# Will this change to a Trainium2 kernel pass its check?

The kernel runs 3 model parts in a row (siglip, confl, internlm) on the 8 cores of one Trainium2 chip. It is written with Tile and Bass and kept as a source tree under src/, which a build step joins into one file. The check builds it, runs it in the instruction-level simulator with the race detector on, and compares the outputs with a reference. The source before the change passes.

## The change

~~~diff
--- a/src/common/attn.py
+++ b/src/common/attn.py
@@ -75,7 +75,8 @@
         (ss, 8): aps(*tensors["qk"]) + banks(e, *SCORES), (tt, 8): aps(P, e.c.ident_b) + banks(e, 2, 3),
         (mx, 8): aps(tensors["small"]) + banks(e, *SCORES), (pp, 8): aps(P, tensors["small"]) + banks(e, *SCORES),
         (ev, 8 - len(by_act)): aps(PT) + banks(e, 2, 3), (ea, len(by_act)): aps(PT) + banks(e, 2, 3),
-        (mo, 4 * len(groups)): aps(tensors["small"], *tensors["send"]) + banks(e, 4, 5, 6, 7),
+        (mo, 4 * len(groups)): aps(*tensors["send"]),
+        (mo, 4 * len(groups) + 1): aps(tensors["small"]) + banks(e, 4, 5, 6, 7),
         **tensors["fill"],
     }
     with e.tc.tile_critical(done=done):
@@ -103,4 +104,6 @@
         empty(7)
         mix(1)
         finish(1)
+        nc.vector.wait_ge(mo, 4 * len(groups))
+        nc.vector.nop().then_inc(mo, 1)
 
--- a/src/common/ffn.py
+++ b/src/common/ffn.py
@@ -36,7 +36,8 @@
         bank = [(0 if i % 2 else 5) + j for j in range(n)]
         done = {
             (pe, n): aps(w, *hid) + banks(e, *bank),
-            (dv, (n + 1) // 2): aps(piece) + banks(e, *bank[0::2]), (ac, n // 2): aps(piece) + banks(e, *bank[1::2]),
+            (dv, (n + 1) // 2): aps(piece), (ac, n // 2): aps(piece),
+            (dv, (n + 1) // 2 + 1): banks(e, *bank[0::2]), (ac, n // 2 + 1): banks(e, *bank[1::2]),
         }
         with e.tc.tile_critical(done=done):
             for j in range(n):
@@ -51,6 +52,9 @@
                     nc.vector.wait_ge(pe, j + 1)
                     nc.vector.tensor_copy(dst, src).then_inc(dv, 1)
                 m += 1
+            for engine, sem, last in ((nc.vector, dv, (n + 1) // 2), (nc.scalar, ac, n // 2)):
+                engine.wait_ge(sem, last)
+                engine.nop().then_inc(sem, 1)
         e.X.claim(f"recv{i}")
         e.X.scatter(recv[i][:], piece[:])
 def total(e, recv, scale, xb, outs, used):
--- a/src/common/norm.py
+++ b/src/common/norm.py
@@ -73,8 +73,8 @@
     mean, var = A.f32(bank[0], W), A.f32(bank[1], W)
     done = {
         (pe, 1): aps(c.ones_b, *used["x"]) + banks(e, bank[0]), (pe, 2): aps(used["sq"], c.ones_b) + banks(e, bank[1], spare),
-        (dv, 1): aps(outs[0]), (dv, 2): aps(outs[1], *used["x"]) + banks(e, bank[0]), (dv, 3): aps(c.rs),
-        (ac, 3): aps(used["sq"], c.eps, c.rs) + banks(e, bank[1]), (ac, 4): aps(c.scrap),
+        (dv, 1): aps(outs[0]), (dv, 2): aps(outs[1]), (dv, 3): aps(c.rs), (dv, 4): aps(*used["x"]) + banks(e, bank[0]),
+        (ac, 3): aps(c.rs), (ac, 4): aps(used["sq"], c.eps, c.scrap) + banks(e, bank[1]),
     }
     with e.tc.tile_critical(done=done):
         for k in range(K):
@@ -94,5 +94,7 @@
         nc.scalar.activation(c.rs[:, 0:W], var, AF.Sqrt, bias=c.eps[:, eps : eps + 1], scale=1.0 / D).then_inc(ac, 1)
         nc.vector.wait_ge(ac, 3)
         nc.vector.reciprocal(c.rs[:, 0:W], c.rs[:, 0:W]).then_inc(dv, 1)
+        nc.vector.wait_ge(dv, 3)
+        nc.vector.nop().then_inc(dv, 1)
         table(e, after).then_inc(ac, 1)
 
--- a/src/common/order.py
+++ b/src/common/order.py
@@ -19,6 +19,9 @@
         return self.n
     def at(self, n=None):
         return (self.sem, self.n if n is None else n)
+    def behind(self, engine):
+        engine.wait_ge(self.sem, self.n)
+        return self(engine.nop())
 def counts(e, *names):
     return [Count(e.sem[n]) for n in names]
 def table(e, func):
--- a/src/common/proj.py
+++ b/src/common/proj.py
@@ -48,10 +48,12 @@
         nc.vector.tensor_tensor(out[:, k0 : k0 + n, :], ps, bias[:, k0 : k0 + n].unsqueeze(2).to_broadcast([128, n, W]), OP.add)
 def back(e, src, K, W, out, bank, used):
     nc, c, A = e.nc, e.c, e.A
-    pe, ac = sems(e, "pe", "ac")
+    pe, dv, ac = sems(e, "pe", "dv", "ac")
     groups = [(k, min(8, K - k)) for k in range(0, K, 8)]
-    cut, n = K * 64, 1 + len(groups)
-    done = {(pe, len(groups)): aps(used["src"], c.ident_b) + banks(e, *bank), (ac, n): aps(used["out"]) + banks(e, *bank)}
+    cut, n = K * 64, len(groups)
+    done = {
+        (pe, len(groups)): aps(used["src"], c.ident_b) + banks(e, *bank), (dv, 1): aps(used["out"]), (ac, n): aps(used["out"]) + banks(e, *bank),
+    }
     with e.tc.tile_critical(done=done):
         for g, (k0, size) in enumerate(groups):
             ps = A.bf(bank[g], size, 128)[0:W]
@@ -61,7 +63,9 @@
             flat, first = ps.rearrange("p k f -> p (k f)"), k0 * 128
             nc.scalar.wait_ge(pe, g + 1)
             if g == 0:
-                nc.scalar.copy(out[0:W, :], flat[:, 0:cut]).then_inc(ac, 1)
+                nc.vector.wait_ge(pe, 1)
+                nc.vector.tensor_copy(out[0:W, :], flat[:, 0:cut]).then_inc(dv, 1)
+                nc.scalar.wait_ge(dv, 1)
             lo = max(first, cut)
             nc.scalar.copy(out[64 : 64 + W, lo - cut : first + size * 128 - cut], flat[:, lo - first :]).then_inc(ac, 1)
 def store(e, out, every, queue="sync"):
--- a/src/confl/last.py
+++ b/src/confl/last.py
@@ -164,11 +164,11 @@
         nc.vector.wait_ge(dv.sem, scaled)
         nc.vector.wait_ge(dv.sem, dv(nc.vector.tensor_tensor(s.cgz[:], s.cgz[:], over(rs, K, N16), OP.mult)))
         dv(nc.vector.tensor_tensor(s.yz[:], s.cgz[:], spread(vec(s, "b_out"), N16), OP.add))
-        done[dv.at()] = aps(s.xz, s.cenz, s.cgz, s.yz, c.rs, s.cols) + banks(e, 3, 4)
+        done[dv.at()] = aps(s.yz)
         done[ac.at()] = aps(s.cenz, s.sqz, c.rs, c.eps) + banks(e, 4)
         piece.empty(dv, ac, (1,))
         done[pe.at()] = aps(s.f2down, *s.hid, s.xmz, s.sqz, c.ident_b, c.ones_b) + banks(e, 0, 1, 2, 3, 4)
-        done[dv.at()] = piece.used()
+        done[dv.at()] = piece.used() + aps(s.xz, s.cenz, s.cgz, c.rs, s.cols) + banks(e, 3, 4)
         done[ac.at()] = piece.used()
     e.X.gather(s.zall[:], s.yz[:].rearrange("p m t -> p (m t)"), hold=True)
     piece.scatter()
--- a/src/internlm/attn.py
+++ b/src/internlm/attn.py
@@ -69,11 +69,11 @@
         nc.scalar.wait_ge(pe.sem, pe(part(64, B)))
         done[pe.at()] = aps(s.pb, s.vb, s.pdiag, s.PT, *s.V, c.ident_b) + banks(e, 0, 3)
         ac(nc.scalar.copy(s.mixT[:], ps.rearrange("p g b -> p (g b)")))
-        done[ac.at()] = aps(s.mixT) + banks(e, 0)
+        done[ac.at()] = aps(s.mixT)
         other.variance()
         other.out(0)
         other.out(1)
         for count, used in other.used().items():
-            done[count.at()] = used
+            done[count.at()] = used + (banks(e, 0) if count is ac else [])
     e.X.gather(s.mall[:], s.mixT[:])
 
--- a/src/schedule.py
+++ b/src/schedule.py
@@ -63,12 +63,13 @@
     cf_proj.window(e)
     cache.turn_keys(e, range(0, 2))
     sg_ffn.turned(e)
+    keep_warm(e, 5, 6)
     arrived(hold=True)
     sg_ffn.send(e)
     cf_proj.project(e)
     e.stream.after(e.cf.mixr)
+    cache.load_keys(e, range(4, 8))
     cf_load.weights_ffn2(e)
-    cache.load_keys(e, range(4, 8))
     sg_ffn.store(e)
     cf_qkv.release(e)
     conv.gate(e)
@@ -96,9 +97,10 @@
     il_qkv.qkv(e)
     il_attn.scores(e, lambda: last.sums(e))
     il_attn.mix(e, last.Norm)
-    il_out.rows(e)
+    keep_warm(e, 6, 6)
     cf_out.turned(e)
     cf_out.send(e)
+    il_out.rows(e)
     il_out.store_rows(e)
     cf_out.store(e)
     il_out.output(e)
--- a/src/siglip/qkv.py
+++ b/src/siglip/qkv.py
@@ -22,35 +22,37 @@
             if k // 2 % 2:
                 nc.scalar.wait_ge(pe.sem, pairs[k // 2])
                 emptied[k] = (ac.sem, ac(nc.scalar.activation(s.hT[:, k, :], src, AF.Identity, bias=b, scale=g)))
-                listed(ac, s.hT[:], *banks(e, k // 2))
+                listed(ac, *banks(e, k // 2))
             else:
                 nc.vector.wait_ge(pe.sem, pairs[k // 2])
                 emptied[k] = (dv.sem, dv(nc.vector.tensor_scalar(s.hT[:, k, :], src, g, b, op0=OP.mult, op1=OP.add)))
-                listed(dv, s.hT[:], *banks(e, k // 2))
-        listed(dv, s.ga[:])
-        listed(ac, *aps(s.ga, s.xn))
+                listed(dv, *banks(e, k // 2))
+        listed(dv, *aps(s.ga, s.hT))
+        listed(ac, *aps(s.ga, s.xn, s.hT), *banks(e, 5))
         nc.vector.wait_ge(pe.sem, rows)
         nc.vector.wait_ge(dv.sem, dv(nc.vector.tensor_copy(s.cols[:, 0:72], A.bf(7, 72))))
         cols = dv(nc.vector.tensor_scalar(s.cols[:, 68:70], s.cols[:, 68:70], SCALE, None, op0=OP.mult))
+        listed(dv, *aps(s.cols), *banks(e, 6))
         def part(bank, j, h, k):
             return nc.tensor.matmul(A.f32(bank, 512)[0:DH], lhsT=s.wqkv[:, j, k, h * DH : (h + 1) * DH], rhs=s.hT[:, k, :], start=k == ORDER[0], stop=k == ORDER[-1])
         for k in ORDER:
             nc.tensor.wait_ge(*emptied[k])
             q0, k0 = part(5, 0, 0, k), part(6, 1, 0, k)
         q0, k0 = pe(q0), pe(k0)
+        listed(pe, *aps(s.wqkv, s.hT, s.xn, s.rows, c.ident_b, c.ones_b), *banks(e, 0, 1, 2, 3, 4, 5, 6))
         nc.tensor.wait_ge(dv.sem, cols)
         for k in ORDER:
             q1 = part(7, 0, 1, k)
         q1 = pe(q1)
-        listed(pe, *aps(s.wqkv, s.hT, s.xn, s.rows, c.ident_b, c.ones_b), *banks(e, 0, 1, 2, 3, 4, 5, 6, 7))
+        listed(pe, *banks(e, 7))
         nc.vector.wait_ge(pe.sem, k0)
         dv(nc.vector.tensor_scalar(s.k0[0:DH, :], A.f32(6, 512)[0:DH], s.cols[0:DH, 70:71], None, op0=OP.add))
-        listed(dv, *aps(s.cols, s.k0), *banks(e, 6, 7))
+        listed(dv, s.k0[:])
         nc.scalar.wait_ge(dv.sem, cols)
         for i, (bank, at) in enumerate(((5, q0), (7, q1))):
             nc.scalar.wait_ge(pe.sem, at)
             out = (s.q0, s.q1)[i]
             ac(nc.scalar.activation(out[0:DH, :], A.f32(bank, 512)[0:DH], AF.Identity, bias=s.cols[0:DH, 68 + i : 69 + i], scale=SCALE))
-            listed(ac, *aps(out), *banks(e, bank))
-        listed(ac, s.cols[:])
+            listed(ac, out[:])
+        listed(ac, *banks(e, 7))
 
~~~

## Review

The change moves semaphore counts that release tiles and banks in siglip/qkv.py, attn.py, ffn.py, norm.py and others. Question: how does src/siglip/qkv.py use its counts, banks and tiles around the listed calls?

~~~text
$ cat -n src/siglip/qkv.py | sed -n '1,70p'
1	from concourse import mybir
2	from src.common.order import aps, banks, counts
3	from src.siglip.config import DH, K, SCALE
4	from src.siglip.norm_in import norm_in
5	OP, AF = mybir.AluOpType, mybir.ActivationFunctionType
6	ORDER = (0, 2, 1, 3, 4, 6, 5, 7, 8)
7	def head(e):
8	    nc, s, A, c = e.nc, e.sg, e.A, e.c
9	    dv, ac, po, pe = counts(e, "dv", "ac", "po", "pe")
10	    done = {}
11	    def listed(count, *tensors):
12	        done.setdefault(count.at(), []).extend(tensors)
13	    with e.tc.tile_critical(done=done):
14	        pairs = norm_in(e, dv, ac, po, pe)
15	        listed(po, *aps(c.mhalf, s.small))
16	        listed(ac, *aps(s.xin0, s.xin2, s.small))
17	        listed(dv, *aps(*s.xin, s.xn, s.small, s.ga16))
18	        rows = pe(nc.tensor.transpose(A.bf(7, 72), s.rows[0:72, :], c.ident_b[0:72, 0:72]))
19	        emptied = {}
20	        for k in ORDER:
21	            src, g, b = A.bf(k // 2, 2, 512)[:, k % 2, :], s.ga[:, 0, k : k + 1], s.ga[:, 1, k : k + 1]
22	            if k // 2 % 2:
23	                nc.scalar.wait_ge(pe.sem, pairs[k // 2])
24	                emptied[k] = (ac.sem, ac(nc.scalar.activation(s.hT[:, k, :], src, AF.Identity, bias=b, scale=g)))
25	                listed(ac, s.hT[:], *banks(e, k // 2))
26	            else:
27	                nc.vector.wait_ge(pe.sem, pairs[k // 2])
28	                emptied[k] = (dv.sem, dv(nc.vector.tensor_scalar(s.hT[:, k, :], src, g, b, op0=OP.mult, op1=OP.add)))
29	                listed(dv, s.hT[:], *banks(e, k // 2))
30	        listed(dv, s.ga[:])
31	        listed(ac, *aps(s.ga, s.xn))
32	        nc.vector.wait_ge(pe.sem, rows)
33	        nc.vector.wait_ge(dv.sem, dv(nc.vector.tensor_copy(s.cols[:, 0:72], A.bf(7, 72))))
34	        cols = dv(nc.vector.tensor_scalar(s.cols[:, 68:70], s.cols[:, 68:70], SCALE, None, op0=OP.mult))
35	        def part(bank, j, h, k):
36	            return nc.tensor.matmul(A.f32(bank, 512)[0:DH], lhsT=s.wqkv[:, j, k, h * DH : (h + 1) * DH], rhs=s.hT[:, k, :], start=k == ORDER[0], stop=k == ORDER[-1])
37	        for k in ORDER:
38	            nc.tensor.wait_ge(*emptied[k])
39	            q0, k0 = part(5, 0, 0, k), part(6, 1, 0, k)
40	        q0, k0 = pe(q0), pe(k0)
41	        nc.tensor.wait_ge(dv.sem, cols)
42	        for k in ORDER:
43	            q1 = part(7, 0, 1, k)
44	        q1 = pe(q1)
45	        listed(pe, *aps(s.wqkv, s.hT, s.xn, s.rows, c.ident_b, c.ones_b), *banks(e, 0, 1, 2, 3, 4, 5, 6, 7))
46	        nc.vector.wait_ge(pe.sem, k0)
47	        dv(nc.vector.tensor_scalar(s.k0[0:DH, :], A.f32(6, 512)[0:DH], s.cols[0:DH, 70:71], None, op0=OP.add))
48	        listed(dv, *aps(s.cols, s.k0), *banks(e, 6, 7))
49	        nc.scalar.wait_ge(dv.sem, cols)
50	        for i, (bank, at) in enumerate(((5, q0), (7, q1))):
51	            nc.scalar.wait_ge(pe.sem, at)
52	            out = (s.q0, s.q1)[i]
53	            ac(nc.scalar.activation(out[0:DH, :], A.f32(bank, 512)[0:DH], AF.Identity, bias=s.cols[0:DH, 68 + i : 69 + i], scale=SCALE))
54	            listed(ac, *aps(out), *banks(e, bank))
55	        listed(ac, s.cols[:])
~~~

The lines showed that src/siglip/qkv.py line 47 reads bank 6 and line 53 banks 5 and 7. The change lists bank 6 and cols at the cols count, bank 5 at an earlier ac count: hazard A, banks or cols reused too early. The same printed lines leave open how counts and banks are formed. Question: what do counts, Count, aps and banks in src/common/order.py do?

~~~text
$ cat -n src/common/order.py | sed -n '1,80p'
1	from concourse import mybir
2	AF = mybir.ActivationFunctionType
3	SEMS = {
4	    "pe": "PE", "ss": "PE scores", "tt": "PE turned", "pv": "PE mixes", "fp": "PE fill",
5	    "dv": "DVE", "mx": "DVE maxima", "ev": "DVE evacuations", "mo": "DVE mixes",
6	    "ac": "ACT", "pp": "ACT exponentials", "ea": "ACT evacuations", "fe": "ACT fill",
7	    "po": "Pool",
8	}
9	def allocate(tc):
10	    return {n: tc.alloc_semaphore(n) for n in SEMS}
11	def sems(e, *names):
12	    return [e.sem[n] for n in names]
13	class Count:
14	    def __init__(self, sem):
15	        self.sem, self.n = sem, 0
16	    def __call__(self, op):
17	        op.then_inc(self.sem, 1)
18	        self.n += 1
19	        return self.n
20	    def at(self, n=None):
21	        return (self.sem, self.n if n is None else n)
22	def counts(e, *names):
23	    return [Count(e.sem[n]) for n in names]
24	def table(e, func):
25	    return e.nc.scalar.activation(e.c.scrap[:, 1:2], e.c.scrap[:, 0:1], func)
26	def busy(e, bank, n):
27	    ones = e.c.ones_b
28	    for _ in range(n):
29	        op = e.nc.tensor.matmul(e.A.f32(bank, 512), lhsT=ones[:], rhs=ones[:, 0:1].to_broadcast([128, 512]), start=True, stop=True)
30	    return op
31	def keep_warm(e, bank, n):
32	    pe = e.sem["pe"]
33	    with e.tc.tile_critical(done={(pe, 1): [e.c.ones_b[:], *banks(e, bank)]}):
34	        busy(e, bank, n).then_inc(pe, 1)
35	def aps(*tensors):
36	    return [t[:] for t in tensors]
37	def banks(e, *numbers):
38	    return [e.A.bank[b][:] for b in numbers]
~~~

Count in src/common/order.py lines 13-21 numbers increments, and keep_warm releases its bank at pe 1. The printed lines do not show what follows the siglip head. Question: in which order does src/schedule.py call the steps, and what stands next to the new keep_warm and the moved load_keys?

~~~text
$ cat -n src/schedule.py | sed -n '1,80p'
1	from src.common import consts
2	from src.common.order import keep_warm
3	from src.confl import attn as cf_attn, conv, ffn as cf_ffn, last, load as cf_load, out as cf_out, proj as cf_proj, qkv as cf_qkv
4	from src.internlm import attn as il_attn, cache, load as il_load, out as il_out, qkv as il_qkv
5	from src.siglip import attn as sg_attn, ffn as sg_ffn, load as sg_load, proj as sg_proj, qkv as sg_qkv
6	def siglip(e):
7	    sg_load.first(e)
8	    e.pid_dve = e.nc.vector.partition_id()
9	    keep_warm(e, 5, 12)
10	    sg_qkv.head(e)
11	    e.pid_pool = e.nc.gpsimd.partition_id()
12	    sg_load.weights(e)
13	    cf_load.weights_ffn1(e)
14	    cf_load.rows(e)
15	    il_load.rows(e)
16	    consts.edges(e)
17	    sg_attn.attention(e)
18	    sg_proj.residual_in(e)
19	    sg_ffn.prepare(e)
20	    keep_warm(e, 6, 18)
21	    e.stream.after(e.sg.mixr)
22	    cache.load_keys(e, range(8, 16))
23	    sg_proj.project(e)
24	    cf_load.vectors(e)
25	    il_load.vectors(e)
26	    cf_load.rotary(e)
27	    cf_ffn.prepare(e, "f1", e.cf.f1up, 6)
28	    e.stream.after(e.sg.hall1)
29	    cf_load.weights_qkv(e)
30	    cache.load_values(e, range(0, 2))
31	    cf_load.diagonals(e, range(0, 1))
32	    keep_warm(e, 7, 6)
33	    sg_ffn.up(e)
34	    cf_load.diagonals(e, range(1, 2))
35	    sg_ffn.down(e)
36	    cf_qkv.prepare(e)
37	    keep_warm(e, 6, 5)
38	    e.stream.after(e.sg.recv2)
39	    cache.load_keys(e, range(0, 4))
40	    sg_ffn.total(e)
41	def confl(e):
42	    cf_ffn.norm_first(e)
43	    cf_load.diagonals(e, range(2, 5))
44	    cache.turn_keys(e, range(8, 13), by_act=True)
45	    keep_warm(e, 5, 4)
46	    e.stream.after(e.cf.hall1)
47	    cf_load.weights_out(e)
48	    il_load.angles(e)
49	    cf_ffn.first(e)
50	    cf_load.diagonals(e, range(5, 8))
51	    keep_warm(e, 6, 8)
52	    cf_ffn.total(e)
53	    cf_qkv.normed(e)
54	    cf_qkv.halo(e)
55	    cache.turn_keys(e, range(13, 16))
56	    keep_warm(e, 5, 4)
57	    e.stream.after(e.cf.hall1)
58	    cf_load.weights_pw1(e, 0)
59	    cf_load.weights_pw1(e, 1)
60	    cf_load.weights_pw2(e)
61	    cf_qkv.qkv(e)
62	    arrived = cf_attn.attention(e)
63	    cf_proj.window(e)
64	    cache.turn_keys(e, range(0, 2))
65	    sg_ffn.turned(e)
66	    arrived(hold=True)
67	    sg_ffn.send(e)
68	    cf_proj.project(e)
69	    e.stream.after(e.cf.mixr)
70	    cf_load.weights_ffn2(e)
71	    cache.load_keys(e, range(4, 8))
72	    sg_ffn.store(e)
73	    cf_qkv.release(e)
74	    conv.gate(e)
75	    il_load.weights_qkv(e)
76	    cache.load_values(e, range(2, 3))
77	    cf_ffn.prepare(e, "f2", e.cf.f2up, 0)
78	    conv.taps(e)
79	    conv.finish(e)
80	    cf_ffn.norm_second(e)
~~~

Hazard B, from the diff: in src/common/attn.py small and the banks 4 to 7 move to a count one later, behind a nop. Question: does src/common/attn.py keep its sends and its readers of small ordered?

~~~text
$ cat -n src/common/attn.py | sed -n '1,80p'
1	from concourse import mybir
2	from src.common.order import aps, banks, sems
3	OP, AF, AX = mybir.AluOpType, mybir.ActivationFunctionType, mybir.AxisListType
4	SCORES = (0, 1, 7)
5	AHEAD = len(SCORES)
6	def attention(e, q, k, v, P, PT, nm, den, send, dh, pad, windows, fill, tensors, by_act):
7	    nc, A = e.nc, e.A
8	    ss, tt, mx, pp, ev, ea, pv, mo = sems(e, "ss", "tt", "mx", "pp", "ev", "ea", "pv", "mo")
9	    fl = fill.sem
10	    width, slots = windows[0][4], P.shape[1]
11	    groups = sorted({w[0] for w in windows})
12	    per = len(windows) // len(groups)
13	    def on_act(i):
14	        return sum(t in by_act for t in range(i + 1))
15	    def emptied(i):
16	        nc.tensor.wait_ge(ev, i + 1 - on_act(i))
17	        if on_act(i):
18	            nc.tensor.wait_ge(ea, on_act(i))
19	    def scores(i):
20	        return A.f32(SCORES[i % AHEAD], 512)
21	    def score(i):
22	        h, t = divmod(i, 4)
23	        if i >= AHEAD:
24	            nc.tensor.wait_ge(pp, i - AHEAD + 1)
25	        nc.tensor.matmul(scores(i), lhsT=q[h][:, t * 128 : (t + 1) * 128], rhs=k[h], start=True, stop=True).then_inc(ss, 1)
26	    def maximum(i):
27	        nc.vector.wait_ge(ss, i + 1)
28	        nc.vector.tensor_reduce(nm[:, i : i + 1], scores(i), axis=AX.X, op=OP.max, negate=True).then_inc(mx, 1)
29	    def exponent(i):
30	        nc.scalar.wait_ge(mx, i + 1)
31	        if i >= slots:
32	            nc.scalar.wait_ge(tt, i - slots + 1)
33	        nc.scalar.activation(P[:, i % slots, :], scores(i), AF.Exp, bias=nm[:, i : i + 1]).then_inc(pp, 1)
34	    def turn(i):
35	        nc.tensor.wait_ge(pp, i + 1)
36	        if i >= 2:
37	            emptied(i - 2)
38	        pt = A.bf(2 + i % 2, 4, 128)
39	        for kt in range(4):
40	            op = nc.tensor.transpose(pt[:, kt, :], P[:, i % slots, kt * 128 : (kt + 1) * 128], e.c.ident_b[:])
41	        op.then_inc(tt, 1)
42	    def empty(i):
43	        h, t = divmod(i, 4)
44	        dst, src = PT[:, h, :, pad + t * 128 : pad + (t + 1) * 128], A.bf(2 + i % 2, 4, 128)
45	        if i in by_act:
46	            nc.scalar.wait_ge(tt, i + 1)
47	            nc.scalar.copy(dst, src).then_inc(ea, 1)
48	        else:
49	            nc.vector.wait_ge(tt, i + 1)
50	            nc.vector.tensor_copy(dst, src).then_inc(ev, 1)
51	    def mix(h):
52	        nc.tensor.wait_ge(fl, fill.v_ready)
53	        for n, (bank, part, parts, first, w) in enumerate(windows):
54	            emptied(4 * h + min(3, (first + w - 1 - pad) // 128))
55	            ps = A.f32(bank + len(groups) * h, parts, dh + 1)[0:w, part, :]
56	            for kt in range(4):
57	                op = nc.tensor.matmul(ps, lhsT=PT[:, h, kt, first : first + w], rhs=v[:, kt, h, :], start=kt == 0, stop=kt == 3)
58	            if (n + 1) % per == 0:
59	                op.then_inc(pv, 1)
60	    def finish(h):
61	        for n, bank in enumerate(groups):
62	            g = len(groups) * h + n
63	            parts = windows[n * per][2]
64	            ps, d = A.f32(bank + len(groups) * h, parts, dh + 1)[0:width], den[0:width, g * per : (g + 1) * per]
65	            nc.vector.wait_ge(pv, g + 1)
66	            nc.vector.reciprocal(d, ps[:, :, dh]).then_inc(mo, 1)
67	            nc.vector.wait_ge(mo, 2 * g + 1)
68	            rows = send(h, n)
69	            for j, (lo, hi, out) in enumerate(rows):
70	                part = d[lo:hi].unsqueeze(2).to_broadcast([hi - lo, per, dh])
71	                op = nc.vector.tensor_tensor(out, ps[lo:hi, :, 0:dh], part, OP.mult)
72	            op.then_inc(mo, 1)
73	    done = {
74	        (pv, 2 * len(groups)): aps(PT, v) + banks(e, 4, 5, 6, 7),
75	        (ss, 8): aps(*tensors["qk"]) + banks(e, *SCORES), (tt, 8): aps(P, e.c.ident_b) + banks(e, 2, 3),
76	        (mx, 8): aps(tensors["small"]) + banks(e, *SCORES), (pp, 8): aps(P, tensors["small"]) + banks(e, *SCORES),
77	        (ev, 8 - len(by_act)): aps(PT) + banks(e, 2, 3), (ea, len(by_act)): aps(PT) + banks(e, 2, 3),
78	        (mo, 4 * len(groups)): aps(tensors["small"], *tensors["send"]) + banks(e, 4, 5, 6, 7),
79	        **tensors["fill"],
80	    }
~~~

Hazard C, from the diff: in src/common/proj.py one copy of back moves from the scalar to the vector engine with its own dv count. Question: what do the lines of back do with out and the banks?

~~~text
$ cat -n src/common/proj.py | sed -n '1,80p'
1	from concourse import mybir
2	from src.common.order import aps, banks, sems, table
3	OP, AF = mybir.AluOpType, mybir.ActivationFunctionType
4	def project(e, K, W, w, xb, out, copy, bank, used, recv=None, bias=None, src=None):
5	    nc, c, A = e.nc, e.c, e.A
6	    pe, dv, ac = sems(e, "pe", "dv", "ac")
7	    cut = K // 2
8	    groups = [(m, min(4, K - m)) for m in range(0, K, 4)]
9	    n0 = 2 if recv is not None else 0
10	    n, nd = n0 + len(groups), n0 + 2 * len(groups)
11	    done = {
12	        (pe, n): aps(w, *used["src"], *([c.ident_b] if n0 else [])) + banks(e, *bank),
13	        (dv, nd - 1): aps(*used["copy"]), (dv, nd): aps(*(used["src"][1:] if n0 else []), *used["x"], *used["cols"], *used["out"]) + banks(e, *bank),
14	        (ac, 1): aps(c.scrap),
15	    }
16	    with e.tc.tile_critical(done=done):
17	        table(e, AF.Sqrt).then_inc(ac, 1)
18	        if recv is not None:
19	            for i, (a, b) in enumerate(((0, cut), (cut, K))):
20	                ps = A.bf(bank[i], b - a, W)
21	                for k in range(a, b):
22	                    op = nc.tensor.transpose(ps[:, k - a, :], recv[:, k * 128 : (k + 1) * 128], c.ident_b[0:W, 0:W])
23	                op.then_inc(pe, 1)
24	                nc.vector.wait_ge(pe, i + 1)
25	                nc.vector.tensor_tensor(src[:, a:b, :], ps, bias[:, a:b].unsqueeze(2).to_broadcast([128, b - a, W]), OP.add).then_inc(dv, 1)
26	        for half, (a, b) in enumerate(((0, cut), (cut, K))):
27	            if n0:
28	                nc.tensor.wait_ge(dv, half + 1)
29	            for g, (m0, size) in enumerate(groups):
30	                ps = A.f32(bank[n0 + g], size, W)
31	                for j in range(size):
32	                    for k in range(a, b):
33	                        op = nc.tensor.matmul(
34	                            ps[:, j, :], lhsT=w[:, k, (m0 + j) * 128 : (m0 + j + 1) * 128], rhs=src[:, k, :],
35	                            start=j + k == 0, stop=k == K - 1, skip_group_check=True,
36	                        )
37	                if half:
38	                    op.then_inc(pe, 1)
39	                    nc.vector.wait_ge(pe, n0 + g + 1)
40	                    for o in (copy, out):
41	                        nc.vector.tensor_tensor(o[:, m0 : m0 + size, :], ps, xb[:, m0 : m0 + size, :], OP.add).then_inc(dv, 1)
42	def turn(nc, c, A, src, K, W, bias, out, bank):
43	    for k0 in range(0, K, 8):
44	        n = min(8, K - k0)
45	        ps = A.bf(bank + k0 // 8, n, W)
46	        for k in range(n):
47	            nc.tensor.transpose(ps[:, k, :], src[:, (k0 + k) * 128 : (k0 + k + 1) * 128], c.ident_b[0:W, 0:W])
48	        nc.vector.tensor_tensor(out[:, k0 : k0 + n, :], ps, bias[:, k0 : k0 + n].unsqueeze(2).to_broadcast([128, n, W]), OP.add)
49	def back(e, src, K, W, out, bank, used):
50	    nc, c, A = e.nc, e.c, e.A
51	    pe, ac = sems(e, "pe", "ac")
52	    groups = [(k, min(8, K - k)) for k in range(0, K, 8)]
53	    cut, n = K * 64, 1 + len(groups)
54	    done = {(pe, len(groups)): aps(used["src"], c.ident_b) + banks(e, *bank), (ac, n): aps(used["out"]) + banks(e, *bank)}
55	    with e.tc.tile_critical(done=done):
56	        for g, (k0, size) in enumerate(groups):
57	            ps = A.bf(bank[g], size, 128)[0:W]
58	            for k in range(size):
59	                op = nc.tensor.transpose(ps[:, k, :], src[:, k0 + k, :], c.ident_b[:])
60	            op.then_inc(pe, 1)
61	            flat, first = ps.rearrange("p k f -> p (k f)"), k0 * 128
62	            nc.scalar.wait_ge(pe, g + 1)
63	            if g == 0:
64	                nc.scalar.copy(out[0:W, :], flat[:, 0:cut]).then_inc(ac, 1)
65	            lo = max(first, cut)
66	            nc.scalar.copy(out[64 : 64 + W, lo - cut : first + size * 128 - cut], flat[:, lo - first :]).then_inc(ac, 1)
67	def store(e, out, every, queue="sync"):
68	    F = every.shape[2]
69	    def body():
70	        for c in range(2):
71	            getattr(e.nc, queue).dma_start(out=out[:, c * F : (c + 1) * F].rearrange("(r p) f -> p r f", p=64), in_=every[64 * c : 64 * c + 64, :, :])
72	    e.X.on_first(queue, body)
~~~

The lines showed back writing both halves of out on the scalar engine. Still open for hazard A is the step after the siglip head. Question: in src/siglip/attn.py, which banks and tiles does the section after qkv head touch first, on which engines?

~~~text
$ cat -n src/siglip/attn.py | sed -n '1,80p'
1	from concourse import mybir
2	from src.common import attn
3	from src.common.order import aps, banks, sems
4	from src.siglip.config import DH, K
5	AF = mybir.ActivationFunctionType
6	class Fill:
7	    v_ready = 5
8	    def __init__(self, e):
9	        self.e = e
10	        self.pe, self.sem = sems(e, "fp", "fe")
11	    def __call__(self, i):
12	        nc, s, A = self.e.nc, self.e.sg, self.e.A
13	        def k1():
14	            nc.scalar.wait_ge(self.pe, 1)
15	            nc.scalar.activation(s.k1[0:DH, :], A.f32(4, 512)[0:DH], AF.Identity, bias=s.cols[0:DH, 71:72]).then_inc(self.sem, 1)
16	        def values():
17	            nc.scalar.wait_ge(self.pe, i + 1)
18	            nc.scalar.copy(s.v[:, 2 * (i - 1) : 2 * i, :, 0:DH], A.f32(4 + i, 2, 2, DH)).then_inc(self.sem, 2)
19	        if i == 0:
20	            ps = A.f32(4, 512)[0:DH]
21	            for k in range(K):
22	                op = nc.tensor.matmul(ps, lhsT=s.wqkv[:, 1, k, DH:], rhs=s.hT[:, k, :], start=k == 0, stop=k == K - 1)
23	            op.then_inc(self.pe, 1)
24	            return k1
25	        if i in (1, 2):
26	            ps = A.f32(4 + i, 2, 2, DH)
27	            for j in range(2):
28	                t = 2 * (i - 1) + j
29	                for k in range(K):
30	                    op = nc.tensor.matmul(
31	                        ps[:, j, :, :].rearrange("p h e -> p (h e)"), lhsT=s.hT[:, k, t * 128 : (t + 1) * 128], rhs=s.wqkv[:, 2, k, :], start=k == 0, stop=k == K - 1
32	                    )
33	            op.then_inc(self.pe, 1)
34	            if i == 1:
35	                nc.tensor.wait_ge(self.sem, 1)
36	            return values
37	def attention(e):
38	    nc, s = e.nc, e.sg
39	    nc.gpsimd.memset(s.v[:, :, :, DH : DH + 1], 1.0)
40	    q, k = [s.q0[:], s.q1[:]], [s.k0[:], s.k1[:]]
41	    fill = Fill(e)
42	    def send(h, n):
43	        out = s.mixs[:].rearrange("p (t a) f -> p t a f", a=2)
44	        return [(64 * a, 64 * a + 64, out[:, :, a, h * DH : (h + 1) * DH]) for a in range(2)]
45	    windows = [(6, t, 4, 128 * t, 128) for t in range(4)]
46	    tensors = {
47	        "qk": [s.q0, s.q1, s.k0, s.k1], "small": s.top, "send": [s.mixs],
48	        "fill": {(fill.pe, 3): aps(s.wqkv, s.hT) + banks(e, 4, 5, 6), (fill.sem, 5): aps(s.k1, s.v, s.cols) + banks(e, 4, 5, 6)},
49	    }
50	    attn.attention(e, q, k, s.v, s.P, s.PT, s.top[:, 0:8], s.top[:, 8:16], send, DH, 0, windows, fill, tensors, (3, 7))
51	    e.X.scatter(s.mixr[:], s.mixs[:])
~~~

The siglip Fill writes bank 4, then 5, then 6. Question: in src/common/attn.py, do scores stand before fill 1 and 2 on the tensor engine?

~~~text
$ cat -n src/common/attn.py | sed -n '73,120p'
73	    done = {
74	        (pv, 2 * len(groups)): aps(PT, v) + banks(e, 4, 5, 6, 7),
75	        (ss, 8): aps(*tensors["qk"]) + banks(e, *SCORES), (tt, 8): aps(P, e.c.ident_b) + banks(e, 2, 3),
76	        (mx, 8): aps(tensors["small"]) + banks(e, *SCORES), (pp, 8): aps(P, tensors["small"]) + banks(e, *SCORES),
77	        (ev, 8 - len(by_act)): aps(PT) + banks(e, 2, 3), (ea, len(by_act)): aps(PT) + banks(e, 2, 3),
78	        (mo, 4 * len(groups)): aps(tensors["small"], *tensors["send"]) + banks(e, 4, 5, 6, 7),
79	        **tensors["fill"],
80	    }
81	    with e.tc.tile_critical(done=done):
82	        for i in range(AHEAD):
83	            score(i)
84	            maximum(i)
85	        exponent(0)
86	        for i in range(8):
87	            rest = fill(i)
88	            if i + 1 < 8:
89	                exponent(i + 1)
90	            if rest:
91	                rest()
92	            if i + AHEAD < 8:
93	                score(i + AHEAD)
94	                maximum(i + AHEAD)
95	            turn(i)
96	            if i - 1 in by_act:
97	                empty(i - 1)
98	            if i not in by_act:
99	                empty(i)
100	            if i == 5:
101	                mix(0)
102	        finish(0)
103	        empty(7)
104	        mix(1)
105	        finish(1)
~~~

Also open is hazard G: src/common/ffn.py frees piece one count before the banks, with nops. Question: who increments dv, ac and pe there?

~~~text
$ cat -n src/common/ffn.py | sed -n '1,80p'
1	from concourse import mybir
2	from src.common.order import aps, banks, sems, table
3	OP, AF = mybir.AluOpType, mybir.ActivationFunctionType
4	def tiles(n):
5	    return [(a, min(128, n - a)) for a in range(0, n, 128)]
6	def up(e, halls, rs, K, w, width, bias, func, hid, used):
7	    nc, A = e.nc, e.A
8	    pe, dv, ac = sems(e, "pe", "dv", "ac")
9	    ms, cut = tiles(width), K // 2
10	    done = {
11	        (pe, len(ms)): aps(w, *halls) + banks(e, *range(len(ms))), (dv, len(ms)): aps(rs) + banks(e, *range(len(ms))),
12	        (ac, len(ms)): aps(*used) + banks(e, *range(len(ms))),
13	    }
14	    for m, t in enumerate(hid):
15	        done[(ac, m + 1)] = [*done.get((ac, m + 1), []), t[:]]
16	    with e.tc.tile_critical(done=done):
17	        for i, (a, b) in enumerate(((0, cut), (cut, K))):
18	            for m, (f, n) in enumerate(ms):
19	                ps = A.f32(m, 8, 64)[0:n]
20	                for k in range(a, b):
21	                    rhs = halls[i][:, :, (k - a) * 64 : (k - a + 1) * 64]
22	                    op = nc.tensor.matmul(ps, lhsT=w[:, k, f : f + n], rhs=rhs, start=k == 0, stop=k == K - 1)
23	                if i:
24	                    op.then_inc(pe, 1)
25	                    nc.vector.wait_ge(pe, m + 1)
26	                    nc.vector.tensor_tensor(ps, ps, rs[0:n], OP.mult).then_inc(dv, 1)
27	                    nc.scalar.wait_ge(dv, m + 1)
28	                    nc.scalar.activation(hid[m][0:n, :], A.f32(m, 512)[0:n], func, bias=bias[0:n, m : m + 1]).then_inc(ac, 1)
29	    e.X.grant("hall", *halls, rs)
30	def down(e, hid, width, w, send, recv):
31	    nc, A = e.nc, e.A
32	    pe, dv, ac = sems(e, "pe", "dv", "ac")
33	    ks, m = tiles(width), 0
34	    for i, piece in enumerate(send):
35	        n = piece.shape[2] // 64
36	        bank = [(0 if i % 2 else 5) + j for j in range(n)]
37	        done = {
38	            (pe, n): aps(w, *hid) + banks(e, *bank),
39	            (dv, (n + 1) // 2): aps(piece) + banks(e, *bank[0::2]), (ac, n // 2): aps(piece) + banks(e, *bank[1::2]),
40	        }
41	        with e.tc.tile_critical(done=done):
42	            for j in range(n):
43	                for k, (_, rows) in enumerate(ks):
44	                    op = nc.tensor.matmul(A.f32(bank[j], 512), lhsT=w[0:rows, k, m * 128 : (m + 1) * 128], rhs=hid[k][0:rows, :], start=k == 0, stop=k == len(ks) - 1)
45	                op.then_inc(pe, 1)
46	                dst, src = piece[:, :, j * 64 : (j + 1) * 64], A.f32(bank[j], 8, 64)
47	                if j % 2:
48	                    nc.scalar.wait_ge(pe, j + 1)
49	                    nc.scalar.copy(dst, src).then_inc(ac, 1)
50	                else:
51	                    nc.vector.wait_ge(pe, j + 1)
52	                    nc.vector.tensor_copy(dst, src).then_inc(dv, 1)
53	                m += 1
54	        e.X.claim(f"recv{i}")
55	        e.X.scatter(recv[i][:], piece[:])
56	def total(e, recv, scale, xb, outs, used):
57	    nc, c, A = e.nc, e.c, e.A
58	    pe, dv, ac = sems(e, "pe", "dv", "ac")
59	    bank, n = [3, 4, 0][: len(recv)], len(recv)
60	    done = {(pe, n): aps(c.ident_b, *recv) + banks(e, *bank), (dv, len(outs) * n): aps(*outs[1:], *used) + banks(e, *bank), (ac, 1): aps(c.scrap)}
61	    done.setdefault((dv, len(outs) * (n - 1) + 1), []).extend(aps(outs[0]))
62	    with e.tc.tile_critical(done=done):
63	        table(e, AF.Sqrt).then_inc(ac, 1)
64	        m = 0
65	        for i, piece in enumerate(recv):
66	            size = piece.shape[2] // 64
67	            for r in range(8):
68	                op = nc.tensor.matmul(A.f32(bank[i], size * 64), lhsT=c.ident_b[:], rhs=piece[:, r, :], start=r == 0, stop=r == 7)
69	            op.then_inc(pe, 1)
70	            nc.vector.wait_ge(pe, i + 1)
71	            for o in outs:
72	                nc.vector.scalar_tensor_tensor(o[:, m : m + size, :], A.f32(bank[i], size, 64), scale, xb[:, m : m + size, :], op0=OP.mult, op1=OP.add).then_inc(dv, 1)
73	            m += size
74	def sums(e, recv, bank):
75	    for b, piece in zip(bank, recv):
76	        for r in range(8):
77	            op = e.nc.tensor.matmul(e.A.f32(b, piece.shape[2]), lhsT=e.c.ident_b[:], rhs=piece[:, r, :], start=r == 0, stop=r == 7)
78	    return op, aps(e.c.ident_b, *recv) + banks(e, *bank)
79	def added(e, dv, recv, bank, scale, xb, outs):
80	    at = []
~~~

Scores 0 to 2 and their q0 and k0 waits precede fill 1 and 2 (attn.py 82-87), and mo and ffn counts are true by their lines. Hazard H is the schedule move. Question: what do rows, store_rows and output in src/internlm/out.py touch?

~~~text
$ cat -n src/internlm/out.py | sed -n '1,60p'
1	from concourse import bass, mybir
2	from src.common.order import aps, banks, sems
3	OP = mybir.AluOpType
4	def rows(e):
5	    nc, s = e.nc, e.il
6	    pe, ac = sems(e, "pe", "ac")
7	    ps = e.A.bf(7, 8, 128)
8	    with e.tc.tile_critical(done={(pe, 1): aps(s.z, e.c.ident_b) + banks(e, 7), (ac, 1): aps(s.rowsz) + banks(e, 7)}):
9	        for k in range(8):
10	            op = nc.tensor.transpose(ps[:, k, :], s.z[:, k, :], e.c.ident_b[:])
11	        op.then_inc(pe, 1)
12	        nc.scalar.wait_ge(pe, 1)
13	        nc.scalar.copy(s.rowsz[:], ps.rearrange("p k f -> p (k f)")).then_inc(ac, 1)
14	def store_rows(e):
15	    e.X.on_first("scalar", lambda: e.nc.scalar.dma_start(out=e.outs[1][384:512, :], in_=e.il.rowsz[:]))
16	def output(e):
17	    nc, s = e.nc, e.il
18	    pe, dv = sems(e, "pe", "dv")
19	    ps = e.A.f32(1, 256)
20	    with e.tc.tile_critical(done={(pe, 1): aps(s.mall, s.wo) + banks(e, 1), (dv, 1): aps(s.y2, s.rowsz) + banks(e, 1)}):
21	        for k in range(16):
22	            op = nc.tensor.matmul(ps, lhsT=s.mall[:, k // 2, (k % 2) * 128 : (k % 2) * 128 + 128], rhs=s.wo[:, k, :], start=k == 0, stop=k == 15)
23	        op.then_inc(pe, 1)
24	        nc.vector.wait_ge(pe, 1)
25	        own = s.rowsz[:, bass.ds((e.pid_dve % 4) * 256, 256)]
26	        nc.vector.tensor_tensor(s.y2[:], ps, own, OP.add).then_inc(dv, 1)
27	    e.X.to_first(s.yall[:], s.y2[:])
28	    e.X.on_first("sync", lambda: nc.sync.dma_start(out=e.outs[2][:, :], in_=s.yall[:].rearrange("p r f -> p (r f)")))
~~~

Rows uses z and rowsz, bank 7. Also open is hazard F: in src/common/norm.py the diff moves x to a new dv 4 key and sq to the ac 4 key. Question: which engine reads x, sq and the two banks, and do the dv and ac increments reach exactly 4 with the change in src/common/norm.py?

~~~text
$ cat -n src/common/norm.py | sed -n '79,100p'
79	    with e.tc.tile_critical(done=done):
80	        for k in range(K):
81	            op = nc.tensor.matmul(mean, lhsT=c.ones_b[:], rhs=xm[:, k, :], start=k == 0, stop=k == K - 1)
82	        op.then_inc(pe, 1)
83	        busy(e, spare, 2)
84	        nc.vector.wait_ge(pe, 1)
85	        for i, (a, b) in enumerate(((0, cut), (cut, K))):
86	            nc.vector.scalar_tensor_tensor(outs[i][:], over(mean, b - a, W), -1.0 / D, x[:, a:b, :], op0=OP.mult, op1=OP.add).then_inc(dv, 1)
87	            nc.scalar.wait_ge(dv, i + 1)
88	            nc.scalar.activation(sq[:, a:b, :], outs[i][:], AF.Square).then_inc(ac, 1)
89	            nc.tensor.wait_ge(ac, i + 1)
90	            for k in range(a, b):
91	                op = nc.tensor.matmul(var, lhsT=c.ones_b[:], rhs=sq[:, k, :], start=k == 0, stop=k == K - 1)
92	        op.then_inc(pe, 1)
93	        nc.scalar.wait_ge(pe, 2)
94	        nc.scalar.activation(c.rs[:, 0:W], var, AF.Sqrt, bias=c.eps[:, eps : eps + 1], scale=1.0 / D).then_inc(ac, 1)
95	        nc.vector.wait_ge(ac, 3)
96	        nc.vector.reciprocal(c.rs[:, 0:W], c.rs[:, 0:W]).then_inc(dv, 1)
97	        table(e, after).then_inc(ac, 1)
~~~

For hazard H, where the conformer output is sent is unseen so far. Question: which tiles and queue do turned, send and store in src/confl/out.py use?

~~~text
$ cat -n src/confl/out.py | sed -n '1,20p'
1	from src.common import proj
2	from src.confl.config import K, W
3	def turned(e):
4	    s = e.cf
5	    proj.back(e, s.yT, K, W, s.yn, [5], {"src": s.yT, "out": s.yn})
6	def send(e):
7	    e.X.to_first(e.cf.yall[:], e.cf.yn[:])
8	def store(e):
9	    proj.store(e, e.outs[1][0:384, :], e.cf.yall[:, 0:6, :], "scalar")
~~~

Turned uses bank 5, yT and yn. The hazards weighed come out ordered, with exchange.py and the stream not read. Question: does the check agree?

## Verdict

1. The change lists tiles and banks at other counts, moves one copy of back to the vector engine, and moves schedule calls.
2. siglip/qkv.py: banks 5 and 6 are released before the q0 and k0 reads at lines 53 and 47. This weighs most. In common/attn.py lines 82-93 score 0 waits for s.q0 and s.k0, and stands ahead of fill 1 and fill 2, which write banks 5 and 6 on the same tensor engine. The order therefore holds through the scores. hT and wqkv are listed before the q1 matmuls, but (fp, 3) in siglip/attn.py line 48 follows them on that engine. cols is written at lines 33-34, both before its count.
3. common/attn.py, ffn.down and src/common/norm.py: each nop waits for the previous value, so the later key is true and reached; the piece and mixs keys still cover their writers.
4. back: the scalar engine waits for dv 1 before its first copy, so the ac counts also cover the vector read of the bank; ac adds exactly one per group.
5. Schedule: rows uses bank 7, z and rowsz; cf_out.turned uses bank 5, yT and yn.
6. Still open: exchange.py and the stream were not read, and code between head and attention likely uses no bank.

Forecast: passes.

## The check

~~~text
tile_stack_siglip_confl_internlm.py: 37 modules, 1970 lines
Relative error of output 0 in the simulator: 3.684e-03
Relative error of output 1 in the simulator: 5.353e-03
Relative error of output 2 in the simulator: 6.357e-03
1 passed
~~~

## What the pass rests on

The check passed, so the answer to the last question is yes. In back of src/common/proj.py the bank is listed at the pe and ac counts and not at dv 1. Question: does removing the scalar wait for dv 1 leave the vector read of bank 5 unordered?

In back of src/common/proj.py the vector engine now reads the first bank into out. The scalar wait for dv 1 is what makes the ac counts cover that vector read. Without it, the section after sg_ffn.turned that writes bank 5, keep_warm(e, 5, 6), waits for the scalar copies and may write the bank while the vector engine still reads it.

~~~diff
--- a/src/common/proj.py
+++ b/src/common/proj.py
@@ -65,7 +65,6 @@
             if g == 0:
                 nc.vector.wait_ge(pe, 1)
                 nc.vector.tensor_copy(out[0:W, :], flat[:, 0:cut]).then_inc(dv, 1)
-                nc.scalar.wait_ge(dv, 1)
             lo = max(first, cut)
             nc.scalar.copy(out[64 : 64 + W, lo - cut : first + size * 128 - cut], flat[:, lo - first :]).then_inc(ac, 1)
 def store(e, out, every, queue="sync"):
~~~

The build should succeed and the race detector should raise RaceCondition on PSUM bank 5, between the vector tensor_copy in back and a tensor engine matmul of the keep_warm that follows sg_ffn.turned.

~~~text
tile_stack_siglip_confl_internlm.py: 37 modules, 1969 lines
E   concourse.bass_interp.WorkerRaceCondition: Worker process crashed during simulation: 1 (exit code 1), 2 (exit code 1), 3 (exit code 1), 4 (exit code 1), 5 (exit code 1), 6 (exit code 1), 7 (exit code 1), 8 (exit code 1)
E   Worker 1 raised bass_rust.PsumBankConflict: PSUM bank conflict (core 0): Activation READ(bank5) and the earlier DVE READ(bank5) both use PSUM bank 5, partitions 0-31, and nothing orders them: the earlier instruction is DVE instruction #302 and engine Activation is only synchronized with DVE instructions through #300. Two engines may not access one 2048-byte PSUM bank within the same 32-partition quadrant at the same time, reads included and whether or not their bytes overlap (here partitions 0-63 on DVE and 0-63 on Activation): the bank is one single-ported RAM per partition and the hardware does not arbitrate. On trn2 the NEFF runs to completion and NRT reports TRAINIUM_NC_ERROR_TYPE_PSUM_COLLISION (NRT_EXEC_COMPLETED_WITH_ERR, code 1004), a colliding read can return corrupted data and a colliding Activation or DVE write is mostly dropped; measured for every pairing of a PE write, an Activation read or write and a DVE read or write in one block, clean across quadrants and across banks. Order the two with a semaphore wait, or put them on different banks. (neuron-cc's scheduler fe
E   Prior Instruction I-2550 : DVE TensorCopy wait:S[dv]>=145 out=[dt.bfloat16@timed_kernel/sg_yn_153_set:[[576, 64], [1, 576]]] in=[dt.bfloat16@bank5_set:[[1024, 64], [1, 576]]]  update:S[dv]++1 layer=timed_kernel
E   Current Instruction I-2551 : ACT TensorCopy wait:S[ac]>=57 out=[dt.bfloat16@timed_kernel/sg_yn_153_set+36864:[[576, 64], [1, 448]]] in=[dt.bfloat16@bank5_set+576:[[1024, 64], [1, 448]]]  update:S[ac]++1 layer=timed_kernel
E   Prior READ AP: PhysicalAccessPattern(ap=[[1024, 64], [1, 576]], offset=0, dtype=dt.bfloat16, dynamic_ap_info=None, memref='bank5', memsetref='bank5_set', shape_register=None, bass_ap=None)
E   Current READ AP: PhysicalAccessPattern(ap=[[1024, 64], [1, 448]], offset=576, dtype=dt.bfloat16, dynamic_ap_info=None, memref='bank5', memsetref='bank5_set', shape_register=None, bass_ap=None)
E   Prior Instruction Traceback:
E     File "test_sim_stack_siglip_confl_internlm.py", line 1161, in test_tile_stack_siglip_confl_internlm
E       _rtest()
E     File "test_sim_stack_siglip_confl_internlm.py", line 867, in test_tile_stack_siglip_confl_internlm
E       _ret = tile_stack_siglip_confl_internlm_kernel(tc, ins, outs)
E     File "src/main.py:36, in tile_stack_siglip_confl_internlm_kernel
E       schedule__run(e)
E     File "src/schedule.py:109, in schedule__run
E       schedule__confl(e)
E     File "src/schedule.py:65, in schedule__confl
E       siglip_ffn__turned(e)
E     File "src/siglip/ffn.py:23, in siglip_ffn__turned
E       common_proj__back(e, s.yT, siglip_config__K, siglip_config__W, s.yn, [5, 6], {"src": s.yT, "out": s.yn})
E     File "src/common/proj.py:67, in common_proj__back
E       nc.vector.tensor_copy(out[0:W, :], flat[:, 0:cut]).then_inc(dv, 1)
E   Current Instruction Traceback:
E     File "test_sim_stack_siglip_confl_internlm.py", line 1161, in test_tile_stack_siglip_confl_internlm
E       _rtest()
E     File "test_sim_stack_siglip_confl_internlm.py", line 867, in test_tile_stack_siglip_confl_internlm
E       _ret = tile_stack_siglip_confl_internlm_kernel(tc, ins, outs)
E     File "src/main.py:36, in tile_stack_siglip_confl_internlm_kernel
E       schedule__run(e)
E     File "src/schedule.py:109, in schedule__run
E       schedule__confl(e)
E     File "src/schedule.py:65, in schedule__confl
E       siglip_ffn__turned(e)
E     File "src/siglip/ffn.py:23, in siglip_ffn__turned
E       common_proj__back(e, s.yT, siglip_config__K, siglip_config__W, s.yn, [5, 6], {"src": s.yT, "out": s.yn})
E     File "src/common/proj.py:69, in common_proj__back
E       nc.scalar.copy(out[64 : 64 + W, lo - cut : first + size * 128 - cut], flat[:, lo - first :]).then_inc(ac, 1)
E   (The other workers' errors are in this exception's `raised`, and on stderr.)
1 failed
~~~

## Why

In back of src/common/proj.py, the vector engine's tensor_copy and the scalar engine's copy both read the first bank, and the scalar wait for dv 1 orders them. The changed kernel passed. With only that wait removed, sg_ffn.turned failed with PsumBankConflict on bank 5, Activation read against the earlier DVE read. The runs do not isolate the other edits, such as those in src/siglip/qkv.py.

The verdict was right, but the try's forecast slipped: it named a RaceCondition with a keep_warm matmul, while the reported conflict lay between two reads inside back, so the later writer stayed untested.

In these versions of back, the reads of the first bank held when both ran on one engine, before the change, and when the dv wait ordered them, after it, and failed when they ran on two engines and nothing ordered them.

Read before the verdict: src/siglip/qkv.py:1-70, src/common/order.py:1-80, src/schedule.py:1-80, src/common/attn.py:1-80, src/common/proj.py:1-80, src/siglip/attn.py:1-80, src/common/attn.py:73-120, src/common/ffn.py:1-80, src/internlm/out.py:1-60, src/common/norm.py:79-100, src/confl/out.py:1-20.
